# Will this change to a Trainium2 kernel pass its check?

The kernel runs 3 model parts in a row (amd135, samvit, qwen05) on the 8 cores of one Trainium2 chip. It is written with Tile and Bass and kept as a source tree under src/, which a build step joins into one file. The check builds it, runs it in the instruction-level simulator with the race detector on, and compares the outputs with a reference. The source before the change passes.

## The change

~~~diff
--- a/src/amd135/attend.py
+++ b/src/amd135/attend.py
@@ -1,6 +1,6 @@
 from src.amd135 import columns, scores
 from src.amd135.config import GROUPS, ORDER, WINDOWS
-from src.common import out, pe, softmax
+from src.common import out, softmax
 BEHIND = {(0, 0): [7], (0, 1): [8], (0, 2): [9], (0, 3): [10, 11], (1, 0): [12], (1, 1): [13], (1, 2): [14]}
 def unit(k, r, i):
     kind, j = ORDER[i]
@@ -11,7 +11,6 @@
     s = k.s
     k.pe.wait_ge(s.qt, r + 1)
     k.pe.wait_ge(s.va, r + 1)
-    pe.warm(k, 3, 10)
     for i in range(7):
         unit(k, r, i)
     late = []
--- a/src/amd135/columns.py
+++ b/src/amd135/columns.py
@@ -20,10 +20,11 @@
         for a in range(2):
             out = pair[:, 512 * a + base :][:, 0 : 2 * n]
             softmax.add_maxima(k, out, a, hd, t.mT[:, g, 32 * w :], n, 2)
-        for u in range(2):
-            for a, h in enumerate(HALVES):
-                out = pair[:, 512 * a + base + u * n :][:, 0:32]
-                last = add(pe, out, t.maskw[h, u], t.eye[h, 1, 0:32], stop=hd == 1 and u == 1)
+    for u in range(2):
+        for a, h in enumerate(HALVES):
+            out = pair[:, 512 * a :][:, 0 : 4 * n].rearrange("p (h u n) -> p h u n", h=2, u=2)[:, :, u, 0:32]
+            one = t.eye[h, 1, 0:32].unsqueeze(1).broadcast_to([64, 2, 32])
+            last = add(pe, out, t.maskw[h, u], one, stop=u == 1)
     last.then_inc(s.st, 1)
 def values(k, r, g, w):
     t, s, pe = k.t, k.s, k.pe
--- a/src/amd135/plan.py
+++ b/src/amd135/plan.py
@@ -1,6 +1,6 @@
 from src.amd135.config import LOADS
 from src.common.stream import blocks, chunks, rows
-WK, WV, WQ, WO = 0, 6, 12, 18
+WK, WQ, WV, WO = 0, 6, 12, 18
 def narrow(r, c):
     return LOADS * r + c // 8, 768 * (c % 8)
 def hidden(r, base, c):
@@ -10,9 +10,9 @@
 def loads(k, r):
     w = {n: rows(k.ins["amd135_w_" + n][r], 6) for n in ("q", "k", "v", "gate", "up")}
     wo, wd = chunks(k.ins["amd135_w_o"][r]), blocks(k.ins["amd135_w_down"][r], 512)
-    yield (0, w["k"]), (6 * 768, w["v"][:, 0:2])
-    yield (0, w["v"][:, 2:6]), (4 * 768, w["q"][:, 0:4])
-    yield (0, w["q"][:, 4:6]), (2 * 768, wo)
+    yield (0, w["k"]), (6 * 768, w["q"][:, 0:2])
+    yield (0, w["q"][:, 2:6]), (4 * 768, w["v"][:, 0:4])
+    yield (0, w["v"][:, 4:6]), (2 * 768, wo)
     for name in ("gate", "up"):
         for c in (0, 3):
             yield (0, w[name][:, c : c + 2]), (2 * 2048, w[name][:, c + 2 : c + 3])
--- a/src/amd135/qkv.py
+++ b/src/amd135/qkv.py
@@ -6,7 +6,7 @@
 def products(k, r):
     t, s, pe = k.t, k.s, k.pe
     ready = -1
-    for i, first in enumerate((WK, WV, WQ)):
+    for i, (first, pair) in enumerate(((WK, 0), (WQ, 2), (WV, 1))):
         for c in range(6):
             if i == 0 and c in (0, 3):
                 pe.wait_ge(s.ht, 4 * r + (1 if c == 0 else 2))
@@ -14,7 +14,7 @@
             if n > ready:
                 pe.wait_ge(s.ld[n % 10], 32 * (n // 10 + 1))
                 ready = n
-            last = wide(pe, t.pair(i), t.hT[:, c], row(k, n, at, 768), c == 0, c == 5)
+            last = wide(pe, t.pair(pair), t.hT[:, c], row(k, n, at, 768), c == 0, c == 5)
             if i == 1 and c in (2, 4):
                 keys_side(k, r, c // 2 - 1)
         last.then_inc(s.qkv, 1)
@@ -53,8 +53,11 @@
     v.wait_ge(s.hk, 8 * r)
     for g in range(PIECES):
         turn(k, 0, 0, 256 * g, 256 * g + 256, t.kr, 4 * r + g)
-    v.wait_ge(s.qkv, 3 * r + 3)
+    v.wait_ge(s.qkv, 3 * r + 2)
+    v.wait_ge(s.kr, 4 * r + 3)
     turn(k, 2, 1, 0, 768, t.qr, 4 * r + 3)
+    v.wait_ge(s.tk, 4 * r + 4)
+    v.tensor_copy(t.qT[:].rearrange("p c n -> p (c n)"), t.bank16(7)[:, 0:768]).then_inc(s.qt, 1)
 def leave(k, r):
     t, s, a = k.t, k.s, k.act
     a.wait_ge(s.rs, 2 * r + 1)
@@ -65,10 +68,7 @@
         a.wait_ge(s.tk, 4 * r + g + 1)
         dst = t.kT[:, 2 * g : 2 * g + 2].rearrange("p c n -> p (c n)")
         a.copy(dst, t.bank16(6 + g % 2)[:, 0:256]).then_inc(s.kt, 1)
-        if g == 1:
-            a.wait_ge(s.qkv, 3 * r + 2)
-            src = t.pair(1)[:, 0:768].rearrange("p (h e) -> p h e", e=64)
-            a.activation(t.vA[:, :, 0:64], src, ACT.Copy, scale=t.stat[:, 1:2]).then_inc(s.va, 1)
-    a.wait_ge(s.tk, 4 * r + 4)
-    a.copy(t.qT[:].rearrange("p c n -> p (c n)"), t.bank16(7)[:, 0:768]).then_inc(s.qt, 1)
+    a.wait_ge(s.qkv, 3 * r + 3)
+    src = t.pair(1)[:, 0:768].rearrange("p (h e) -> p h e", e=64)
+    a.activation(t.vA[:, :, 0:64], src, ACT.Copy, scale=t.stat[:, 1:2]).then_inc(s.va, 1)
 
--- a/src/common/consts.py
+++ b/src/common/consts.py
@@ -57,8 +57,10 @@
     for j, name in enumerate(("amd135_cos", "amd135_sin")):
         turn = ins[name][:, :].rearrange("(j r i) f -> r j i f", r=CORES, i=16)
         k.sp.dma_start(t.cs2[:, j], turn[k.me]).then_inc(s.lt, 16)
-    k.act.dma_start(t.tq[:], k.tab_rows[k.act.partition_id()]).then_inc(s.lm, 16)
-    k.act.dma_start(t.tabB[:], k.tab_keys[:, :].broadcast_to([P, 512])).then_inc(s.lm, 16)
+def load_masks(k):
+    t, s = k.t, k.s
+    k.sp.dma_start(t.tq[:], k.tab_rows[k.me]).then_inc(s.lm, 16)
+    k.sp.dma_start(t.tabB[:], k.tab_keys[:, :].broadcast_to([P, 512])).then_inc(s.lm, 16)
 def build_turns(k):
     t, s, v = k.t, k.s, k.dve
     v.wait_ge(s.lt, 32)
--- a/src/schedule.py
+++ b/src/schedule.py
@@ -37,7 +37,12 @@
     used = [None] * RING + plan.used(s, 0) + plan.used(s, 1)
     for r in range(LAYERS):
         n, loads = LOADS * r, list(plan.loads(k, r))
-        stream.fill_all(k, n, loads[0:3], used[n:])
+        stream.fill_all(k, n, loads[0:1], used[n:])
+        if r == 0:
+            consts.load_turns(k)
+        stream.fill_all(k, n + 1, loads[1:3], used[n + 1 :])
+        if r == 0:
+            consts.load_masks(k)
         k.sp.wait_ge(s.lv, 16 * r + 16)
         stream.fill_all(k, n + 3, loads[3:], used[n + 3 :])
         if r == 0:
@@ -61,7 +66,6 @@
     s = k.s
     tensors = k.used(AMD135) + [k.y0_all[:, :, :]]
     with k.tc.tile_critical(done=k.ended(tensors, (s.ep, s.ea, s.ev, s.eg, s.es))):
-        consts.load_turns(k)
         feed(k)
         for r in range(LAYERS):
             norm.rms(k, 2 * r, 2 * r, consts.gain(k, 6 * r), EPS)
~~~

## Review

The diff reorders the q, k and v products in src/amd135/qkv.py, swaps WQ and WV, and moves the vA and qT copies. This read asks which waits, banks and increments surround those copies in qkv.py.

~~~text
$ cat -n src/amd135/qkv.py | sed -n '1,75p'
1	from src.amd135.plan import WK, WQ, WV, narrow
2	from src.common.kinds import ACT, ALU, P
3	from src.common.pe import flips, wide
4	from src.common.stream import row
5	PIECES = 3
6	def products(k, r):
7	    t, s, pe = k.t, k.s, k.pe
8	    ready = -1
9	    for i, first in enumerate((WK, WV, WQ)):
10	        for c in range(6):
11	            if i == 0 and c in (0, 3):
12	                pe.wait_ge(s.ht, 4 * r + (1 if c == 0 else 2))
13	            n, at = narrow(r, first + c)
14	            if n > ready:
15	                pe.wait_ge(s.ld[n % 10], 32 * (n // 10 + 1))
16	                ready = n
17	            last = wide(pe, t.pair(i), t.hT[:, c], row(k, n, at, 768), c == 0, c == 5)
18	            if i == 1 and c in (2, 4):
19	                keys_side(k, r, c // 2 - 1)
20	        last.then_inc(s.qkv, 1)
21	        if i == 1:
22	            keys_side(k, r, 2)
23	    queries_side(k, r)
24	def keys_side(k, r, g):
25	    t, s = k.t, k.s
26	    k.pe.wait_ge(s.kr, 4 * r + g + 1)
27	    if g == 2:
28	        k.pe.wait_ge(s.kt, 3 * r + 1)
29	    flips(k.pe, t.bank16(6 + g % 2), t.kr, 2 * g, 2, t.eye[:, 0]).then_inc(s.tk, 1)
30	def queries_side(k, r):
31	    t, s = k.t, k.s
32	    k.pe.wait_ge(s.kr, 4 * r + 4)
33	    k.pe.wait_ge(s.kt, 3 * r + 2)
34	    flips(k.pe, t.bank16(7), t.qr, 0, 6, t.eye[:, 0]).then_inc(s.tk, 1)
35	def turn(k, bank, which, c0, c1, out, n):
36	    t, s, v = k.t, k.s, k.dve
37	    h = (c1 - c0) // 64
38	    quarter = lambda ap: ap.rearrange("p (h t e) -> p h t e", t=2, e=32)
39	    src, a, b = quarter(t.pair(bank)[:, c0:c1]), quarter(t.ra[:, c0:c1]), quarter(t.rb[:, c0:c1])
40	    cos = t.csr[:, 2 * which].unsqueeze(1).unsqueeze(1).broadcast_to([P, h, 2, 32])
41	    sin = t.csr[:, 2 * which + 1].unsqueeze(1).broadcast_to([P, h, 32])
42	    v.tensor_tensor(a, src, cos, ALU.mult)
43	    v.scalar_tensor_tensor(b[:, :, 0], src[:, :, 1], -1.0, sin, ALU.mult, ALU.mult)
44	    v.tensor_tensor(b[:, :, 1], src[:, :, 0], sin, ALU.mult).then_inc(s.rp, 1)
45	    v.wait_ge(s.rp, n + 1)
46	    v.tensor_tensor(out[:, c0:c1], t.ra[:, c0:c1], t.rb[:, c0:c1], ALU.add).then_inc(s.kr, 1)
47	def turns(k, r):
48	    t, s, v = k.t, k.s, k.dve
49	    v.wait_ge(s.rs, 2 * r + 1)
50	    v.tensor_scalar(t.csr[:], t.cs[:], t.stat[:, 1:2], None, ALU.mult).then_inc(s.cs, 1)
51	    v.wait_ge(s.qkv, 3 * r + 1)
52	    v.wait_ge(s.cs, r + 1)
53	    v.wait_ge(s.hk, 8 * r)
54	    for g in range(PIECES):
55	        turn(k, 0, 0, 256 * g, 256 * g + 256, t.kr, 4 * r + g)
56	    v.wait_ge(s.qkv, 3 * r + 3)
57	    turn(k, 2, 1, 0, 768, t.qr, 4 * r + 3)
58	def leave(k, r):
59	    t, s, a = k.t, k.s, k.act
60	    a.wait_ge(s.rs, 2 * r + 1)
61	    if r:
62	        a.wait_ge(s.lk, 48 * r)
63	        a.wait_ge(s.lv, 16 * r)
64	    for g in range(PIECES):
65	        a.wait_ge(s.tk, 4 * r + g + 1)
66	        dst = t.kT[:, 2 * g : 2 * g + 2].rearrange("p c n -> p (c n)")
67	        a.copy(dst, t.bank16(6 + g % 2)[:, 0:256]).then_inc(s.kt, 1)
68	        if g == 1:
69	            a.wait_ge(s.qkv, 3 * r + 2)
70	            src = t.pair(1)[:, 0:768].rearrange("p (h e) -> p h e", e=64)
71	            a.activation(t.vA[:, :, 0:64], src, ACT.Copy, scale=t.stat[:, 1:2]).then_inc(s.va, 1)
72	    a.wait_ge(s.tk, 4 * r + 4)
73	    a.copy(t.qT[:].rearrange("p c n -> p (c n)"), t.bank16(7)[:, 0:768]).then_inc(s.qt, 1)
~~~

In qkv.py, lines 25-34 wait on s.kr and s.kt, and lines 72-73 put the qT copy on act behind the line 62-63 waits; the diff moves it to dve. Hazards: qT overwritten early, keys landed late, masks with changed accumulation. This read of the diffed columns.py asks how the mask adds open and close the banks.

~~~text
$ cat -n src/amd135/columns.py | sed -n '1,70p'
1	from src.amd135.config import UNITS, first_unit
2	from src.common import softmax
3	from src.common.pe import add
4	HALVES = (slice(0, 64), slice(64, 128))
5	FIRST = (0, 0, 64, 96)
6	def scores(k, r, g, w):
7	    t, s, pe = k.t, k.s, k.pe
8	    m, n = 12 * r + 4 * g + w, 128 - 32 * w
9	    if w == 0:
10	        pe.wait_ge(s.kl, 6 * r + 2 * g + 2)
11	        pe.wait_ge(s.mxf, UNITS * r + first_unit("T", g) + 1)
12	    pair = softmax.open_columns(k, m)
13	    for hd in range(2):
14	        hp, base = 2 * g + hd, 2 * n * hd
15	        for u in range(2):
16	            for a, h in enumerate(HALVES):
17	                out = pair[:, 512 * a + base + u * n :][:, 0:n]
18	                kb = 2 * w + u
19	                add(pe, out, t.kt[h, hp, 128 * kb : 128 * kb + 128], t.qT[h, hp, 32 * w :], start=hd == 0 and u == 0)
20	        for a in range(2):
21	            out = pair[:, 512 * a + base :][:, 0 : 2 * n]
22	            softmax.add_maxima(k, out, a, hd, t.mT[:, g, 32 * w :], n, 2)
23	        for u in range(2):
24	            for a, h in enumerate(HALVES):
25	                out = pair[:, 512 * a + base + u * n :][:, 0:32]
26	                last = add(pe, out, t.maskw[h, u], t.eye[h, 1, 0:32], stop=hd == 1 and u == 1)
27	    last.then_inc(s.st, 1)
28	def values(k, r, g, w):
29	    t, s, pe = k.t, k.s, k.pe
30	    m, lo = 12 * r + 4 * g + w, FIRST[w]
31	    n = 128 - lo
32	    pe.wait_ge(s.ex, m + 1)
33	    if w == 0:
34	        pe.wait_ge(s.va, r + 1)
35	        pe.wait_ge((s.vr0, s.vr1)[r], 16)
36	        if 3 * r + g:
37	            pe.wait_ge(s.mi, 3 * r + g)
38	    for hd in range(2):
39	        for a in range(2):
40	            hl = 2 * hd + a
41	            v0 = 65 * (4 * g + hl)
42	            for u in range(2):
43	                at = (2 * hd + u) * n
44	                out = t.bank(3)[lo:128, 65 * hl : 65 * hl + 65]
45	                first, end = w == 0 and hl == 0 and u == 0, w == 3 and hl == 3 and u == 1
46	                last = add(pe, out, t.pT[:, m % 4, a, at : at + n], t.vg[:, 2 * w + u, v0 : v0 + 65], start=first, stop=end)
47	    last.then_inc(s.pvd, 1)
~~~

The diff names, among others, semaphores qt, va, kt, tk, kr, qkv, lm, lt, hk and lv. This grep asks for the lines in src/ that increment or wait on these, without lv and with rp added, to see which orders the moved copies took part in.

~~~text
$ grep -rnE '\bs\.(qt|va|kt|tk|kr|rp|qkv|lm|lt|hk)\b' src
src/samvit/swap.py:5:    k.pool.wait_ge(s.kt, 3 * ROUND + 1)
src/samvit/swap.py:7:    k.pool.wait_ge(s.va, ROUND + 1)
src/samvit/plan.py:22:    return [(s.qkv, 8), (s.qkv, 9), (s.o, 3)] + [(s.gu, 20)] * 3 + [(s.dn, 3)] * 3
src/samvit/attend.py:55:        pe.wait_ge(s.va, ROUND + 1)
src/samvit/attend.py:68:    k.pe.wait_ge(s.qt, ROUND + 1)
src/samvit/attend.py:70:    k.pe.wait_ge(s.va, ROUND + 1)
src/samvit/qkv.py:14:    turned(k, 0, WK).then_inc(s.qkv, 1)
src/samvit/qkv.py:20:    last.then_inc(s.qkv, 1)
src/samvit/qkv.py:22:    turned(k, 2, WQ).then_inc(s.qkv, 1)
src/samvit/qkv.py:37:    k.dve.wait_ge(s.qkv, 7)
src/samvit/qkv.py:38:    k.dve.tensor_tensor(t.kT[:], rows(0), over(B_K), ALU.add).then_inc(s.kt, 1)
src/samvit/qkv.py:39:    k.act.wait_ge(s.qkv, 8)
src/samvit/qkv.py:40:    k.act.copy(t.vA[:, :, 0:64], t.pair(1)[:, 0:768].rearrange("p (h e) -> p h e", e=64)).then_inc(s.va, 1)
src/samvit/qkv.py:41:    k.dve.wait_ge(s.qkv, 9)
src/samvit/qkv.py:42:    k.dve.scalar_tensor_tensor(t.qT[:], rows(2), 0.125, over(B_Q8), ALU.mult, ALU.add).then_inc(s.qt, 1)
src/schedule.py:45:            k.sp.wait_ge(s.qt, 1)
src/common/consts.py:59:        k.sp.dma_start(t.cs2[:, j], turn[k.me]).then_inc(s.lt, 16)
src/common/consts.py:60:    k.act.dma_start(t.tq[:], k.tab_rows[k.act.partition_id()]).then_inc(s.lm, 16)
src/common/consts.py:61:    k.act.dma_start(t.tabB[:], k.tab_keys[:, :].broadcast_to([P, 512])).then_inc(s.lm, 16)
src/common/consts.py:64:    v.wait_ge(s.lt, 32)
src/common/consts.py:70:    v.wait_ge(s.lm, 32)
src/common/consts.py:95:            k.sp.wait_ge(s.hk, 4)
src/common/consts.py:105:            k.pool.tensor_copy(out, t.hank32[0:32, :, 32 * i : 32 * i + 256]).then_inc(s.hk, 1)
src/common/consts.py:106:            k.pool.wait_ge(s.hk, 4 * a + i + 1)
src/common/consts.py:111:    k.pe.wait_ge(s.qt, 2)
src/amd135/plan.py:22:    return [(s.qkv, 3 * r + 2), (s.qkv, 3 * r + 3), (s.o, r + 1)] + [(s.gu, 8 * r + 8)] * 4 + [(s.dn, r + 1)] * 2
src/amd135/columns.py:34:        pe.wait_ge(s.va, r + 1)
src/amd135/attend.py:12:    k.pe.wait_ge(s.qt, r + 1)
src/amd135/attend.py:13:    k.pe.wait_ge(s.va, r + 1)
src/amd135/qkv.py:20:        last.then_inc(s.qkv, 1)
src/amd135/qkv.py:26:    k.pe.wait_ge(s.kr, 4 * r + g + 1)
src/amd135/qkv.py:28:        k.pe.wait_ge(s.kt, 3 * r + 1)
src/amd135/qkv.py:29:    flips(k.pe, t.bank16(6 + g % 2), t.kr, 2 * g, 2, t.eye[:, 0]).then_inc(s.tk, 1)
src/amd135/qkv.py:32:    k.pe.wait_ge(s.kr, 4 * r + 4)
src/amd135/qkv.py:33:    k.pe.wait_ge(s.kt, 3 * r + 2)
src/amd135/qkv.py:34:    flips(k.pe, t.bank16(7), t.qr, 0, 6, t.eye[:, 0]).then_inc(s.tk, 1)
src/amd135/qkv.py:44:    v.tensor_tensor(b[:, :, 1], src[:, :, 0], sin, ALU.mult).then_inc(s.rp, 1)
src/amd135/qkv.py:45:    v.wait_ge(s.rp, n + 1)
src/amd135/qkv.py:46:    v.tensor_tensor(out[:, c0:c1], t.ra[:, c0:c1], t.rb[:, c0:c1], ALU.add).then_inc(s.kr, 1)
src/amd135/qkv.py:51:    v.wait_ge(s.qkv, 3 * r + 1)
(50 lines in all)
~~~

The grep showed waits on qt and va at attend.py 12-13 and lm waited on at consts.py 70; the list was cut at 40 of 50 lines. This read of schedule.py, a diffed file, asks what order each engine runs and what sp blocks on around line 45.

~~~text
$ cat -n src/schedule.py | sed -n '1,80p'
1	from concourse import mybir
2	from src.amd135 import attend, finish, gather, mlp, plan, qkv
3	from src.amd135.config import EPS, LAYERS, LOADS
4	from src.common import consts, norm, out, pe, stream
5	from src.common.arena import RING
6	from src.common.kinds import BF, CORES, P
7	from src.qwen05 import begin, cache
8	from src.qwen05 import config as q_config
9	from src.qwen05 import finish as q_finish
10	from src.qwen05 import mix as q_mix
11	from src.qwen05 import mlp as q_mlp
12	from src.qwen05 import norm as q_norm
13	from src.qwen05 import out as q_out
14	from src.qwen05 import plan as q_plan
15	from src.qwen05 import qkv as q_qkv
16	from src.qwen05 import scores as q_scores
17	from src.samvit import attend as sam_attend
18	from src.samvit import config as sam_config
19	from src.samvit import finish as sam_finish
20	from src.samvit import mlp as sam_mlp
21	from src.samvit import plan as sam_plan
22	from src.samvit import qkv as sam_qkv
23	from src.samvit import swap
24	AMD135 = """ring kg vg kt eye mask maskw vecs cs csr x xb hT ra rb kr qr kT vA qT mE mL mT pT rs4 mix mixT sg hid hidT stat
25	xs brow hank turn mnew tabT vrow gains hank32 cs2 tq tabB kn"""
26	SAMVIT = "ring eye vecs brow hank x xb hT kT vA qT mE mT pT rs4 mix mixT hid hidT stat lnst xs kp vp kn kpos xq"
27	QWEN05 = """ring eye vecs turn ones ones32 mnew stat kpos xq pgh pgx yq qx qa qs qm qh qk qc qg qn vt ma mb mc nm d28 qw qwn rq qo
28	ph px sq hq yp ys yb yo"""
29	def first_meeting(k):
30	    t, nc = k.t, k.nc
31	    nc.gpsimd.memset(t.knock[:], 0.0)
32	    with k.tc.collective(replica_groups=[list(range(CORES))], shared_outs=[t.knocks[:]], sems=1) as cc:
33	        inc = cc.remote_dma_broadcast_einops(t.knocks[:], t.knock[:], remote_sem=cc.sems[0], repeat="R p f -> S p R f")
34	        cc.wait_inc(cc.sems[0], inc, acquire=[t.knocks[:]], block_collective=True)
35	def feed(k):
36	    s = k.s
37	    used = [None] * RING + plan.used(s, 0) + plan.used(s, 1)
38	    for r in range(LAYERS):
39	        n, loads = LOADS * r, list(plan.loads(k, r))
40	        stream.fill_all(k, n, loads[0:3], used[n:])
41	        k.sp.wait_ge(s.lv, 16 * r + 16)
42	        stream.fill_all(k, n + 3, loads[3:], used[n + 3 :])
43	        if r == 0:
44	            consts.load_later(k)
45	            k.sp.wait_ge(s.qt, 1)
46	            consts.load_bias(k)
47	    k.sp.wait_ge(s.pvd, 24)
48	    cache.load(k)
49	    n = sam_config.FIRST_LOAD
50	    stream.fill_all(k, n, list(sam_plan.loads(k))[0:3], used[n:])
51	def feed_more(k):
52	    s = k.s
53	    used, n = plan.used(s, 1)[2:] + sam_plan.used(s), sam_config.FIRST_LOAD + 3
54	    loads = list(sam_plan.loads(k))[3:]
55	    k.sp.wait_ge(s.lxa, 16)
56	    stream.fill_all(k, n, loads[0:3], used)
57	    k.sp.wait_ge(s.lpv, 16)
58	    stream.fill_all(k, n + 3, loads[3:], used[3:])
59	    stream.fill_all(k, q_config.FIRST_LOAD, q_plan.loads(k), used[6:])
60	def amd135(k):
61	    s = k.s
62	    tensors = k.used(AMD135) + [k.y0_all[:, :, :]]
63	    with k.tc.tile_critical(done=k.ended(tensors, (s.ep, s.ea, s.ev, s.eg, s.es))):
64	        consts.load_turns(k)
65	        feed(k)
66	        for r in range(LAYERS):
67	            norm.rms(k, 2 * r, 2 * r, consts.gain(k, 6 * r), EPS)
68	            if r == 0:
69	                consts.build_turns(k)
70	                pe.warm(k, 5, 10)
71	            qkv.products(k, r)
72	            qkv.turns(k, r)
73	            qkv.leave(k, r)
74	            (consts.build_masks, consts.build_later)[r](k)
75	            gather.keys_and_values(k, r)
76	            attend.emit(k, r)
77	            weight = lambda c, r=r: stream.row(k, *plan.narrow(r, plan.WO + c), 768)
78	            out.product(k, r, 0, weight)
79	            out.turn(k, r, 1)
80	            out.turned(k, r, 1)
~~~

Line 70 of consts.py holds a dve wait on s.lm and lines 59-61 hold the moved transfers. This read asks what is built from tq and tabB, which engine waits for it, and what line 111 waits on.

~~~text
$ cat -n src/common/consts.py | sed -n '40,119p'
40	        nc.scalar.dma_start(out, ins[name][:, :].rearrange("l (p c) -> p l c", c=6))
41	def build(k):
42	    nc, t = k.nc, k.t
43	    v = nc.vector
44	    v.tensor_copy(t.eye[:], t.tabA[:].rearrange("p (n f) -> p n f", n=3))
45	    v.tensor_copy(t.vecs[:, 0:24], t.gains[:, 0:24])
46	    v.tensor_copy(t.x[:], t.xb[:])
47	    nc.gpsimd.memset(t.stat[:, 15:16], -0.5)
48	    nc.gpsimd.memset(t.vA[:], 1.0)
49	    nc.gpsimd.memset(t.mE[:], 0.0)
50	    nc.gpsimd.memset(t.mT[:], 0.0)
51	    nc.gpsimd.memset(t.pT[:, 1], 0.0)
52	    nc.gpsimd.memset(t.ones[:], 1.0)
53	    nc.gpsimd.memset(t.ones32[:], 1.0)
54	    nc.gpsimd.memset(t.brow[:], 0.0)
55	def load_turns(k):
56	    t, s, ins = k.t, k.s, k.ins
57	    for j, name in enumerate(("amd135_cos", "amd135_sin")):
58	        turn = ins[name][:, :].rearrange("(j r i) f -> r j i f", r=CORES, i=16)
59	        k.sp.dma_start(t.cs2[:, j], turn[k.me]).then_inc(s.lt, 16)
60	    k.act.dma_start(t.tq[:], k.tab_rows[k.act.partition_id()]).then_inc(s.lm, 16)
61	    k.act.dma_start(t.tabB[:], k.tab_keys[:, :].broadcast_to([P, 512])).then_inc(s.lm, 16)
62	def build_turns(k):
63	    t, s, v = k.t, k.s, k.dve
64	    v.wait_ge(s.lt, 32)
65	    v.tensor_copy(t.cs[:, 0:2], t.cs2[:])
66	    v.tensor_scalar(t.cs[:, 2:4], t.cs2[:], 0.125, None, ALU.mult).then_inc(s.ct, 1)
67	    v.wait_ge(s.ct, 1)
68	def build_masks(k):
69	    t, s, v = k.t, k.s, k.dve
70	    v.wait_ge(s.lm, 32)
71	    v.tensor_scalar(t.mask[:], t.tabB[:].rearrange("p (r i) -> p r i", r=8), t.tq[:], NEG, ALU.is_gt, ALU.mult).then_inc(s.ct, 1)
72	    v.wait_ge(s.ct, 2)
73	    rows = t.mask[:, :, 0:32].rearrange("p r (u i) -> p u r i", u=2)
74	    v.tensor_copy(t.maskw[:].rearrange("p u (r i) -> p u r i", r=8), rows).then_inc(s.ct, 1)
75	    k.pe.wait_ge(s.ct, 3)
76	def load_later(k):
77	    t, s, ins, sp = k.t, k.s, k.ins, k.sp
78	    for name, col, n in GAINS:
79	        sp.dma_start(t.gains[:, col : col + n], ins[name][:].rearrange("(p c) -> p c", c=n)).then_inc(s.lc, 16)
80	    for name, _, row, n in CHUNKED:
81	        sp.dma_start(t.vrow[row : row + n, :], ins[name][:].rearrange("(n p) -> n p", p=P)).then_inc(s.lc, 16)
82	    for i, name in enumerate(("qwen05_cos", "qwen05_sin")):
83	        src = bass.AP(tensor=ins[name][:, :].tensor, offset=0, ap=[[32, 1], [0, 4], [1, 32]])
84	        dst = t.vrow[TURNS + i : TURNS + i + 1, :].rearrange("p (n e) -> p n e", n=4)
85	        sp.dma_start(dst, src).then_inc(s.lc, 16)
86	    sp.dma_start(t.tabT[:], k.tab_turn[:, :]).then_inc(s.lc, 16)
87	    for name, row, n in BROWS:
88	        sp.dma_start(t.brow[row : row + n, :], ins[name][:].rearrange("(n f) -> n f", f=768)).then_inc(s.lb, 16)
89	def load_bias(k):
90	    t, s = k.t, k.s
91	    parity = k.me % 2
92	    bias = k.ins["samvit_pos_bias"][:, :]
93	    for a in range(2):
94	        if a:
95	            k.sp.wait_ge(s.hk, 4)
96	        src = bass.AP(tensor=bias.tensor, offset=2047 * a + 896 - 128 * parity, ap=[[1, 32], [4094, 6], [1, 352]])
97	        k.sp.dma_start(t.hank32[0:32], src).then_inc(s.lh, 16)
98	def spread_bias(k):
99	    t, s = k.t, k.s
100	    k.pool.wait_ge(s.kl, 6)
101	    for a in range(2):
102	        k.pool.wait_ge(s.lh, 16 * a + 16)
103	        for i in range(4):
104	            out = t.hank[32 * i : 32 * i + 32, a]
105	            k.pool.tensor_copy(out, t.hank32[0:32, :, 32 * i : 32 * i + 256]).then_inc(s.hk, 1)
106	            k.pool.wait_ge(s.hk, 4 * a + i + 1)
107	def build_later(k):
108	    t, s, v = k.t, k.s, k.dve
109	    k.pe.wait_ge(s.lc, 16 * 14)
110	    columns = t.bank16(7)[:, 0:NROWS]
111	    k.pe.wait_ge(s.qt, 2)
112	    k.pe.transpose(columns, t.vrow[0:NROWS, :], t.eye[0:NROWS, 0, 0:NROWS]).then_inc(s.lv2, 1)
113	    v.wait_ge(s.lv2, 1)
114	    v.tensor_copy(t.vecs[:, 24:48], t.gains[:, 24:48])
115	    v.tensor_copy(t.vecs[:, 60:74], t.gains[:, 60:74])
116	    v.tensor_scalar(t.vecs[:, 48:54], columns[:, 0:6], 0.125, None, ALU.mult)
117	    v.tensor_copy(t.vecs[:, 54:60], columns[:, 6:12])
118	    v.tensor_copy(t.vecs[:, 74:NVEC], columns[:, 12:NROWS]).then_inc(s.lv2, 1)
119	    v.tensor_copy(t.turn[:], t.tabT[:].rearrange("p (n f) -> p n f", n=5))
~~~

The diff writes pair(2) second instead of third, so its earlier readers matter. This grep asks which lines of src/amd135 and elsewhere in src/ take a bank, bank16 or pair.

~~~text
$ grep -rnE '(bank|bank16|pair|octet|quad)\(' src
src/qwen05/mix.py:12:    sums, mixes = t.bank(0)[0:64, 0:28], t.bank(7)[0:64, 0:28]
src/qwen05/mix.py:30:    v.reciprocal(t.rq[0:64], t.bank(0)[0:64, 0:28]).then_inc(s.qd, 1)
src/qwen05/mix.py:36:            last = v.tensor_tensor(out, t.bank(7)[0:64, src], t.rq[0:64, src], ALU.mult)
src/qwen05/norm.py:10:    sums = t.bank(1)[:, 0:14]
src/qwen05/mlp.py:13:            out = t.bank(4 + i)[0:hn, 16 * j : 16 * j + 16].rearrange("p (r b) -> p r b", b=2)
src/qwen05/mlp.py:22:        last = k.act.activation(t.sq[0:rows, cols], t.bank(4)[0:rows, cols], ACT.Silu)
src/qwen05/mlp.py:26:        last = k.dve.tensor_tensor(t.hq[0:rows, cols], t.bank(5)[0:rows, cols], t.sq[0:rows, cols], ALU.mult)
src/qwen05/mlp.py:32:        out = t.bank(6)[:, 16 * m : 16 * m + 16]
src/qwen05/mlp.py:39:    k.dve.tensor_copy(t.yp[:], t.bank(6)[:, 0:112]).then_inc(s.qd, 1)
src/qwen05/finish.py:16:        last = k.pe.transpose(t.bank16(7)[0:16, 128 * c : 128 * c + 128], t.yb[:, c], t.eye[:, 0])
src/qwen05/finish.py:19:    src = t.bank16(7)[0:16, 0:896].rearrange("t (c p) -> t c p", c=CHUNKS)
src/qwen05/begin.py:5:    out = t.bank(0)[:, 0:14].rearrange("p (c b) -> p c b", b=2)
src/qwen05/cache.py:12:        bank = t.bank16(6 + bk % 2)
src/qwen05/cache.py:22:        (eng.copy if bk % 2 == 0 else eng.tensor_copy)(out, t.bank16(6 + bk % 2)[:, :]).then_inc(sem, 1)
src/qwen05/scores.py:14:                add(pe, t.bank(4 + a)[:, c : c + 7], t.kpos[h, bk, jp], q, start=bk == 0 and jp == 0)
src/qwen05/scores.py:16:        out = t.bank(4 + kv)[0:2, N : N + 14]
src/qwen05/scores.py:20:        last = add(pe, t.bank(4 + kv)[0:2, N : N + 14], t.eye[rows, 1, 0:2], t.mnew[rows, :], stop=True)
src/qwen05/scores.py:26:        src = t.bank(4 + a)[:, 0:N].rearrange("p (k j g) -> p k g j", k=4, j=8)
src/qwen05/scores.py:33:        new = t.bank(4 + kv)[0:2, N : N + 14].rearrange("p (g b) -> p b g", b=2)
src/qwen05/scores.py:37:    pe.matmul(t.bank(6)[0:28, 0:128], t.mc[:], t.eye[:, 0], start=True, stop=True).then_inc(s.qp, 1)
src/qwen05/scores.py:39:    v.tensor_reduce(t.nm[0:28], t.bank(6)[0:28, 0:128], X, ALU.max, negate=True).then_inc(s.qd, 1)
src/qwen05/scores.py:45:        out = t.bank(4 + a)[:, 0:N].rearrange("p (k j g) -> p k j g", k=4, j=8)
src/qwen05/scores.py:48:        last = add(pe, t.bank(4 + a)[0:2, N : N + 14].rearrange("p (g b) -> p g b", b=2), t.ones[0:28, 0:2], own, stop=True)
src/qwen05/scores.py:52:    both = t.pair(2)[:].rearrange("p (a n) -> p a n", a=2)
src/qwen05/qkv.py:11:        out = t.bank(2)[:, 2 * m : 2 * m + 2]
src/qwen05/qkv.py:21:    v.tensor_tensor(t.qk[:], t.bank(2)[:, 0:18].rearrange("p (m b) -> p m b", b=2), bias, ALU.add).then_inc(s.qd, 1)
src/qwen05/qkv.py:23:    bank = t.bank(3)
src/qwen05/out.py:9:    out = t.bank(2)[:, 0:14].rearrange("p (m b) -> p m b", b=2)
src/samvit/mlp.py:24:    wide(pe, t.pair(j % 2), bias(k, B_UP + j), t.brow, True, False)
src/samvit/mlp.py:29:        last = wide(pe, t.pair(j % 2), t.hT[:, c], row(k, n, at, 768), False, c == 5)
src/samvit/mlp.py:36:    flips(k.pe, t.bank16(6 + j % 2), t.hid[:, j % 2], 0, 6, t.eye[:, 0], 6).then_inc(s.th, 1)
src/samvit/mlp.py:40:        wide(pe, t.pair(2), bias(k, B_DOWN), t.brow, True, False)
src/samvit/mlp.py:46:        last = wide(pe, t.pair(2), t.hidT[:, c], row(k, n, at, 768), False, c == 23)
src/samvit/mlp.py:55:        a.activation(t.hid[:, j % 2], t.pair(j % 2)[:, 0:768], ACT.Gelu_apprx_tanh).then_inc(s.hid, 1)
src/samvit/mlp.py:61:        v.tensor_copy(dst, t.bank16(6 + j % 2)[:, 0:768]).then_inc(s.hT2, 1)
src/samvit/swap.py:6:    sends.to_pair(k, t.kp, t.kT[:].rearrange("p c n -> p (c n)"), s.pk, s.lpk)
src/samvit/swap.py:8:    sends.to_pair(k, t.vp, t.vA[:].rearrange("p h e -> p (h e)"), s.pv, s.lpv)
src/samvit/finish.py:11:    k.dve.tensor_tensor(t.xb[:], t.x[:], t.pair(2)[:, 0:768], ALU.add).then_inc(s.x, 1)
src/samvit/attend.py:28:    k.dve.tensor_copy(t.mT[0:66, g, :], t.bank(n % softmax.RING)[0:66, 0:128]).then_inc(s.mxf, 1)
src/samvit/attend.py:63:                out_ = t.bank(3)[:, 65 * hl : 65 * hl + 65]
(81 lines in all)
~~~

Closed by schedule.py 38-46 and consts.py 68-75: ring loads before the masks have no release wait for layer 0, while sp 45 waits on qt before hank32. Open: what memory hank32, tq, tabB, vrow and qT share. This read of the arena that schedule.py 5 imports asks for their placement.

~~~text
$ cat -n src/common/arena.py | sed -n '1,80p'
1	from concourse import mybir
2	from src.common.kinds import BF, F32, P
3	BYTES = {BF: 2, F32: 4}
4	RING, SLOT = 10, 6144
5	ROWS = [
6	    ("ring", [RING, SLOT], BF, None),
7	    ("kg", [8, 768], BF, None),
8	    ("vg", [8, 780], BF, None),
9	    ("kt", [6, 1024], BF, None),
10	    ("eye", [3, P], BF, None),
11	    ("mask", [8, 64], BF, None),
12	    ("maskw", [2, P], BF, None),
13	    ("vecs", [96], F32, None),
14	    ("brow", [768], BF, None),
15	    ("cs", [4, 32], F32, None),
16	    ("csr", [4, 32], F32, None),
17	    ("hank", [2, 6, 256], BF, None),
18	    ("turn", [5, P], BF, None),
19	    ("ones", [P], BF, None),
20	    ("ones32", [P], F32, None),
21	    ("mnew", [14], BF, None),
22	    ("tabT", [640], F32, None),
23	    ("vrow", [P], BF, None),
24	    ("gains", [76], BF, None),
25	    ("x", [768], F32, None),
26	    ("xb", [768], BF, None),
27	    ("hT", [6, P], BF, None),
28	    ("ra", [768], BF, None),
29	    ("rb", [768], BF, None),
30	    ("kr", [768], BF, None),
31	    ("qr", [768], BF, None),
32	    ("kT", [6, P], BF, None),
33	    ("vA", [12, 65], BF, None),
34	    ("qT", [6, P], BF, None),
35	    ("mE", [3, 66], BF, None),
36	    ("mL", [6], BF, None),
37	    ("mT", [3, P], BF, None),
38	    ("pT", [4, 2, 512], BF, None),
39	    ("rs4", [3, 4], F32, None),
40	    ("mix", [768], BF, None),
41	    ("mixT", [6, P], BF, None),
42	    ("sg", [2, 512], BF, "@pT"),
43	    ("hid", [2, 768], BF, "@pT+4096"),
44	    ("hidT", [24, P], BF, None),
45	    ("stat", [16], F32, None),
46	    ("lnst", [16], F32, None),
47	    ("hank32", [6, 352], BF, "@rb"),
48	    ("xs", [768], BF, "@qr"),
49	    ("kp", [2, 768], BF, "@kt"),
50	    ("vp", [2, 780], BF, "@kt+3072"),
51	    ("kn", [4, 1024], BF, "@kg"),
52	    ("kpos", [4, 8, P], BF, "@vg"),
53	    ("xq", [896], BF, "@ra"),
54	    ("pgh", [8, 14], BF, "@rb+256"),
55	    ("pgx", [8, 14], F32, "@rb+512"),
56	    ("yq", [8, 112], F32, "@kt"),
57	    ("qx", [7, 2], F32, "@pT"),
58	    ("qa", [7, 2], F32, "@pT+64"),
59	    ("qs", [7, 2], F32, "@pT+128"),
60	    ("qm", [8], F32, "@pT+192"),
61	    ("qh", [7, 2], BF, "@pT+256"),
62	    ("qk", [9, 2], BF, "@pT+320"),
63	    ("qc", [30], F32, "@pT+384"),
64	    ("qg", [14, 2], BF, "@pT+512"),
65	    ("qn", [2], BF, "@pT+576"),
66	    ("vt", [P], BF, "@pT+640"),
67	    ("ma", [28], F32, "@pT+896"),
68	    ("mb", [28], F32, "@pT+1024"),
69	    ("mc", [28], BF, "@pT+1152"),
70	    ("nm", [1], F32, "@pT+1216"),
71	    ("d28", [28], BF, "@pT+1280"),
72	    ("qw", [2, 224], BF, "@pT+1344"),
73	    ("qwn", [2, 14], BF, "@pT+2240"),
74	    ("rq", [28], F32, "@pT+2304"),
75	    ("qo", [7, 2], BF, "@pT+2432"),
76	    ("ph", [7, 2], BF, "@pT+2496"),
77	    ("px", [7, 2], F32, "@pT+2560"),
78	    ("sq", [80], BF, "@pT+2624"),
79	    ("hq", [80], BF, "@pT+2816"),
80	    ("yp", [112], F32, "@pT+3008"),
~~~

The bank list was cut at 40 of 81 lines and did not show the amd135 and common writers of pair(2). This grep narrows to src/common/norm.py and asks which lines there touch a bank or pair, define a function or wait.

~~~text
$ grep -rnE '(bank|bank16|pair)\(|^def |wait_ge|\.pe\b.*wait|softmax\.RING|^RING|^[A-Z]+ =' src/common/norm.py
3:def rms(k, n, need, gains, eps):
5:    k.act.wait_ge(s.x, need)
7:    k.dve.wait_ge(s.x, need)
11:        k.dve.wait_ge(s.tp, 2 * n + half + 1)
12:        src = t.bank16(6 + half)[:, 0:384].rearrange("p (c n) -> p c n", c=3)
15:def root(k, n, eps):
17:    k.pool.wait_ge(s.ss, n + 1)
19:    k.pool.wait_ge(s.st3, n + 1)
21:def turn(k, n):
23:    k.pe.wait_ge(s.xb, n + 1)
25:        flips(k.pe, t.bank16(6 + half), t.xb, 3 * half, 3, t.eye[:, 0], 6).then_inc(s.tp, 1)
26:def layer(k, n, i, need, gain, bias, eps):
28:    v.wait_ge(s.x, need)
33:    v.wait_ge(s.bn, 2 * i + 1)
35:    k.pool.wait_ge(s.bn, 2 * i + 2)
37:    k.pool.wait_ge(s.st3, n + 1)
39:    v.wait_ge(s.rs, n + 1)
44:            v.wait_ge(s.tp, 2 * n + c // 3 + 1)
45:        src = t.bank16(6 + c // 3)[:, 128 * (c % 3) :][:, 0:128]
~~~

columns.py 12 opens its pair through softmax.open_columns, and the diff changes where the stop flag falls. This read asks which banks it opens, what the pe waits for there, and how add_maxima accumulates.

~~~text
$ cat -n src/common/softmax.py | sed -n '1,80p'
1	from src.common.kinds import ACT, ALU, P, X
2	from src.common.pe import add
3	RING = 3
4	KEPT = 4
5	def open_unit(k, n):
6	    if n >= RING:
7	        k.pe.wait_ge(k.s.mxf, n - RING + 1)
8	    return k.t.bank(n % RING)
9	def row_maxima(k, n, out, per=1):
10	    k.dve.wait_ge(k.s.mx, n + 1)
11	    src = k.t.bank(n % RING).rearrange("p (h c) -> p h c", h=per)
12	    k.dve.tensor_reduce(out, src, X, ALU.max, negate=True).then_inc(k.s.mxf, 1)
13	def column(t, g, a, hd, count):
14	    at = 64 * a + hd
15	    return t.mE[:, g, at : at + count]
16	def flip_maxima(k, bank, g, n):
17	    eye = k.t.eye[:].rearrange("p n f -> p (n f)")[:, 0:128]
18	    for at in range(0, n, 128):
19	        width = min(128, n - at)
20	        last = add(k.pe, bank[0:66, at : at + width], k.t.mE[:, g], eye[:, 0:width], start=at == 0, stop=True)
21	    return last
22	def add_maxima(k, out, a, r, mT, n, copies):
23	    half = slice(64 * a, 64 * a + 64)
24	    one = k.t.eye[half, 1, r : r + 1].broadcast_to([64, P])
25	    rows = mT[half].unsqueeze(1).broadcast_to([64, copies, n])
26	    add(k.pe, out.rearrange("p (u n) -> p u n", u=copies), one, rows)
27	def weights(k, m, n, at=0):
28	    t, s = k.t, k.s
29	    k.act.wait_ge(s.st, m + 1)
30	    if m >= KEPT:
31	        k.act.wait_ge(s.pvd, m - KEPT + 1)
32	    src = t.pair(2 + m % 2)[:].rearrange("p (a n) -> p a n", a=2)[:, :, 0 : 4 * n].rearrange("p a (h n) -> p a h n", n=n)
33	    out = t.pT[:, m % KEPT, :, 0 : 4 * (n + at)].rearrange("p a (h n) -> p a h n", n=n + at)[:, :, :, at:]
34	    k.act.activation(out, src, ACT.Exp).then_inc(s.ex, 1)
35	def open_columns(k, m):
36	    if m >= 2:
37	        k.pe.wait_ge(k.s.ex, m - 1)
38	    return k.t.pair(2 + m % 2)
39	def mixed(k, gi, g, done):
40	    t, s = k.t, k.s
41	    k.dve.wait_ge(s.pvd, done)
42	    src = t.bank(3)[:, 0:260].rearrange("p (h e) -> p h e", e=65)
43	    k.dve.reciprocal(t.rs4[:, g].unsqueeze(2), src[:, :, 64:65]).then_inc(s.rv, 1)
44	    k.dve.wait_ge(s.rv, gi + 1)
45	    out = t.mix[:, 256 * g : 256 * g + 256].rearrange("p (h e) -> p h e", e=64)
46	    over = t.rs4[:, g].unsqueeze(2).broadcast_to([P, 4, 64])
47	    k.dve.tensor_tensor(out, src[:, :, 0:64], over, ALU.mult).then_inc(s.mi, 1)
~~~

arena.py 47 puts hank32 at rb; qt now follows the dve adds and tk 4, which closes its rb, kr and qr readers. softmax.py 35-38 gives pairs 2 and 3 to columns. The printed rows lack tq, tabB and cs2, so this read asks where those three lie.

~~~text
$ cat -n src/common/arena.py | sed -n '80,150p'
80	    ("yp", [112], F32, "@pT+3008"),
81	    ("ys", [112], F32, "@pT+3456"),
82	    ("yb", [7, 16], BF, "@pT+3904"),
83	    ("yo", [896], BF, "@pT+4160"),
84	    ("tabA", [384], F32, "@hidT"),
85	    ("tabB", [512], F32, "@hidT+1536"),
86	    ("tq", [1], F32, "@hidT+3584"),
87	    ("cs2", [2, 32], BF, None),
88	    ("knock", [16], BF, None),
89	    ("knocks", [8, 16], BF, None),
90	]
91	BANKS = 8
92	class Arena:
93	    def __init__(self, nc):
94	        size, at = {}, {}
95	        top = 0
96	        for name, shape, kind, place in ROWS:
97	            n = BYTES[kind]
98	            for d in shape:
99	                n *= d
100	            size[name] = n
101	            if place is None:
102	                at[name] = top
103	                top += -(-n // 64) * 64
104	            else:
105	                host, _, more = place[1:].partition("+")
106	                at[name] = at[host] + int(more or 0)
107	        base = -(-nc.sbuf_base // 64) * 64
108	        self.slab = nc.alloc_sbuf_tensor("arena", [P, top + base - nc.sbuf_base], mybir.dt.uint8)
109	        self.names = [row[0] for row in ROWS]
110	        for name, shape, kind, _ in ROWS:
111	            setattr(self, name, nc.alloc_sbuf_tensor_at(name, [P, *shape], kind, offset=base + at[name]))
112	        self.pairs = [nc.alloc_psum_tensor(f"pair{i}", [P, 1024], F32) for i in range(BANKS // 2)]
113	    def bank(self, i):
114	        return self.pairs[i // 2][:, 512 * (i % 2) : 512 * (i % 2) + 512]
115	    def bank16(self, i):
116	        return self.bank(i).bitcast(BF)
117	    def pair(self, i):
118	        return self.pairs[i]
~~~

schedule.py 75 runs gather.keys_and_values after the copies whose order changes, and sp 41 waits on lv. This read asks which engines send kT and vA, on which waits, and what raises kl, lk and lv.

~~~text
$ cat -n src/amd135/gather.py | sed -n '1,60p'
1	from src.amd135.config import PAIRS
2	from src.amd135.qkv import PIECES
3	from src.common import exchange
4	def keys_and_values(k, r):
5	    t, s = k.t, k.s
6	    if r:
7	        exchange.wait_credits(k, s.crd, r)
8	    for g in range(PIECES):
9	        k.pool.wait_ge(s.kt, 3 * r + g + 1)
10	        piece = t.kT[:, 2 * g : 2 * g + 2].rearrange("p c n -> p (c n)")
11	        exchange.gather(k, t.kg[:, :, 256 * g : 256 * g + 256], piece, s.ka[r][g], s.lk)
12	    k.pool.wait_ge(s.va, r + 1)
13	    exchange.gather_rows(k, t.vg, t.vA[:].rearrange("p h e -> p (h e)"), (s.vr0, s.vr1)[r], s.lv)
14	    in_order(k, r)
15	def in_order(k, r):
16	    t, s = k.t, k.s
17	    src = t.kg[:].rearrange("p r (h b i) -> p h b r i", h=PAIRS, b=8)
18	    for hp in range(PAIRS):
19	        if hp % 2 == 0:
20	            k.pool.wait_ge(s.ka[r][hp // 2], exchange.ARRIVED)
21	        out = t.kt[:, hp].rearrange("p (b r i) -> p b r i", b=8, r=8)
22	        k.pool.tensor_copy(out, src[:, hp]).then_inc(s.kl, 1)
23	def release(k, r):
24	    s = k.s
25	    k.pool.wait_ge(s.pvd, 12 * r + 12)
26	    exchange.give_credits(k, s.crd, s.crl)
~~~

attend.py 12-13 wait on qt and va, then the diff drops the warm-up. This read asks where row units and column scores first touch banks.

~~~text
$ cat -n src/amd135/attend.py | sed -n '1,60p'
1	from src.amd135 import columns, scores
2	from src.amd135.config import GROUPS, ORDER, WINDOWS
3	from src.common import out, pe, softmax
4	BEHIND = {(0, 0): [7], (0, 1): [8], (0, 2): [9], (0, 3): [10, 11], (1, 0): [12], (1, 1): [13], (1, 2): [14]}
5	def unit(k, r, i):
6	    kind, j = ORDER[i]
7	    if kind == "E" and j % 2 == 0:
8	        k.pe.wait_ge(k.s.ka[r][j // 2], 16)
9	    {"E": scores.early, "L": scores.late, "T": scores.flip}[kind](k, r, j)
10	def emit(k, r):
11	    s = k.s
12	    k.pe.wait_ge(s.qt, r + 1)
13	    k.pe.wait_ge(s.va, r + 1)
14	    pe.warm(k, 3, 10)
15	    for i in range(7):
16	        unit(k, r, i)
17	    late = []
18	    for g in range(GROUPS):
19	        for w in range(WINDOWS):
20	            columns.scores(k, r, g, w)
21	            for i in BEHIND.get((g, w), ()):
22	                unit(k, r, i)
23	            for job in late:
24	                columns.values(k, r, *job)
25	            late = [(g, w)]
26	        if g == 2:
27	            out.turn(k, r, 0)
28	    columns.values(k, r, *late[0])
29	    for i, (kind, j) in enumerate(ORDER):
30	        scores.maxima(k, r, kind, j)
31	        if i == 11:
32	            softmax.mixed(k, 3 * r, 0, 12 * r + 4)
33	    softmax.mixed(k, 3 * r + 1, 1, 12 * r + 8)
34	    out.turned(k, r, 0)
35	    softmax.mixed(k, 3 * r + 2, 2, 12 * r + 12)
36	    for g in range(GROUPS):
37	        for w in range(WINDOWS):
38	            softmax.weights(k, 12 * r + 4 * g + w, 128 - 32 * w, 32 if w == 1 else 0)
~~~

The body of pe.py was not shown, so add and warm stay unread; this weighs as a small open risk. The printed lines close the orders on qt, va, kr, tk and lm, and hank32 at rb. The question for the check is whether the reordered kernel passes.

## Verdict

1. The change makes Q the second product and V the third, moves the qT copy to dve, the vA copy behind the kT copies, merges mask adds, and moves table loads onto sp.
2. Ring: load 0 holds K and Q0-1, load 1 Q2-5 and V0-3, load 2 V4-5 and wo. plan.py 22 releases them at qkv 3r+2, 3r+3 and o, which matches the new order.
3. ra/rb: the wait on qkv 3r+3 formerly followed keys_side(2); the new dve wait on kr 4r+3 is explicit beside qkv 3r+2.
4. Waits: keys_side needs kr (from K only), and for g=2 kt 3r+1; queries_side needs kr 4r+4 and kt 3r+2. Act reaches both kt counts before its V wait, and dve waits for tk 4r+4 after the q turn, so no cycle appears.
5. Banks: attend.py 12-13 waits on qt and va, after the dve reads of bank 7 and the act reads of bank 6 and pair 1.
6. hank32 lies at rb over kr and qr; qt follows tk 4, hence their readers. qT's old readers precede tk 4r+4 on pe.
7. tabB and tq lie in hidT, apart from tabA; dve waits for lm 32, and sp issues them before its lv wait.
8. Mask adds cover the same columns, and stop still falls last. The heaviest risk is the merged add's shape, since pe.add was unread, as were the mlp's readers of pair 2; both likely hold.

Forecast: passes.

## The check

~~~text
tile_stack_amd135_samvit_qwen05.py: 42 modules, 1631 lines
Relative error of output 0 in the simulator: 5.981e-03
Relative error of output 1 in the simulator: 7.619e-03
Relative error of output 2 in the simulator: 8.322e-03
1 passed
~~~

## What the pass rests on

The check passed with relative errors 5.981e-03, 7.619e-03 and 8.322e-03. The new dve wait on kr 4r+3 orders the reads of ra and rb by the third key add before the q turn's writes. This grep asks what docs/ says about ordering between instructions on one engine.

~~~text
$ grep -rnE 'same engine|same-engine|pipelin|RaceCondition' docs
(library or docs, not printed)
~~~

The wait on tk 4r+4 crosses two engines and feeds attention. The question is how the kernel fails without it.

The wait on s.tk at 4r+4 holds the moved dve copy into qT until pe has flipped qr into bank 7. The pe flips come after the whole V product, while dve arrives straight after the q turn. Without the wait, dve reads bank 7 too early: in layer 0, norm.py 12 used columns 0-383 and the key flips 256, so columns 384-767 are likely unwritten. The read should fail as uninitialized, before the pe flips can race with it.

~~~diff
--- a/src/amd135/qkv.py
+++ b/src/amd135/qkv.py
@@ -56,7 +56,6 @@
     v.wait_ge(s.qkv, 3 * r + 2)
     v.wait_ge(s.kr, 4 * r + 3)
     turn(k, 2, 1, 0, 768, t.qr, 4 * r + 3)
-    v.wait_ge(s.tk, 4 * r + 4)
     v.tensor_copy(t.qT[:].rearrange("p c n -> p (c n)"), t.bank16(7)[:, 0:768]).then_inc(s.qt, 1)
 def leave(k, r):
     t, s, a = k.t, k.s, k.act
~~~

A bad read in layer 0: the simulator likely reports uninitialized bytes of pair3 read by the dve tensor_copy into qT; if those bytes count as written, a RaceCondition on the same bank.

~~~text
tile_stack_amd135_samvit_qwen05.py: 42 modules, 1630 lines
E   concourse.bass_interp.WorkerRaceCondition: Worker process crashed during simulation: 1 (exit code 1), 2 (exit code 1), 3 (exit code 1), 4 (exit code 1), 5 (exit code 1), 6 (exit code 1), 7 (exit code 1), 8 (exit code 1)
E   Worker 1 raised bass_rust.PsumBankConflict: PSUM bank conflict (core 0): DVE READ(pair3) and the earlier Activation READ(pair3) both use PSUM bank 7, partitions 0-31, and nothing orders them: the earlier instruction is Activation instruction #6 and engine DVE is only synchronized with Activation instructions through #4. Two engines may not access one 2048-byte PSUM bank within the same 32-partition quadrant at the same time, reads included and whether or not their bytes overlap (here partitions 0-127 on Activation and 0-127 on DVE): the bank is one single-ported RAM per partition and the hardware does not arbitrate. On trn2 the NEFF runs to completion and NRT reports TRAINIUM_NC_ERROR_TYPE_PSUM_COLLISION (NRT_EXEC_COMPLETED_WITH_ERR, code 1004), a colliding read can return corrupted data and a colliding Activation or DVE write is mostly dropped; measured for every pairing of a PE write, an Activation read or write and a DVE read or write in one block, clean across quadrants and across banks. Order the two with a semaphore wait, or put them on different banks. (neuron-cc's schedul
E   Prior Instruction I-411 : ACT TensorCopy wait:S[tk]>=2 out=[dt.bfloat16@timed_kernel/kT_120_set+256:[[768, 128], [1, 256]]] in=[dt.bfloat16@pair3_set+1024:[[2048, 128], [1, 256]]]  update:S[kt]++1 layer=timed_kernel
E   Current Instruction I-406 : DVE TensorCopy out=[dt.bfloat16@timed_kernel/qT_122_set:[[768, 128], [1, 768]]] in=[dt.bfloat16@pair3_set+1024:[[2048, 128], [1, 768]]]  update:S[qt]++1 layer=timed_kernel
E   Prior READ AP: PhysicalAccessPattern(ap=[[2048, 128], [1, 256]], offset=1024, dtype=dt.bfloat16, dynamic_ap_info=None, memref='pair3', memsetref='pair3_set', shape_register=None, bass_ap=None)
E   Current READ AP: PhysicalAccessPattern(ap=[[2048, 128], [1, 768]], offset=1024, dtype=dt.bfloat16, dynamic_ap_info=None, memref='pair3', memsetref='pair3_set', shape_register=None, bass_ap=None)
E   Prior Instruction Traceback:
E     File "test_sim_stack_amd135_samvit_qwen05.py", line 1161, in test_tile_stack_amd135_samvit_qwen05
E       _rtest()
E     File "test_sim_stack_amd135_samvit_qwen05.py", line 867, in test_tile_stack_amd135_samvit_qwen05
E       _ret = tile_stack_amd135_samvit_qwen05_kernel(tc, ins, outs)
E     File "src/main.py:13, in tile_stack_amd135_samvit_qwen05_kernel
E       schedule__run(common_ctx__Ctx(tc, ins, outs))
E     File "src/schedule.py:159, in schedule__run
E       schedule__amd135(k)
E     File "src/schedule.py:77, in schedule__amd135
E       amd135_qkv__leave(k, r)
E     File "src/amd135/qkv.py:69, in amd135_qkv__leave
E       a.copy(dst, t.bank16(6 + g % 2)[:, 0:256]).then_inc(s.kt, 1)
E   Current Instruction Traceback:
E     File "test_sim_stack_amd135_samvit_qwen05.py", line 1161, in test_tile_stack_amd135_samvit_qwen05
E       _rtest()
E     File "test_sim_stack_amd135_samvit_qwen05.py", line 867, in test_tile_stack_amd135_samvit_qwen05
E       _ret = tile_stack_amd135_samvit_qwen05_kernel(tc, ins, outs)
E     File "src/main.py:13, in tile_stack_amd135_samvit_qwen05_kernel
E       schedule__run(common_ctx__Ctx(tc, ins, outs))
E     File "src/schedule.py:159, in schedule__run
E       schedule__amd135(k)
E     File "src/schedule.py:76, in schedule__amd135
E       amd135_qkv__turns(k, r)
E     File "src/amd135/qkv.py:59, in amd135_qkv__turns
E       v.tensor_copy(t.qT[:].rearrange("p c n -> p (c n)"), t.bank16(7)[:, 0:768]).then_inc(s.qt, 1)
E   (The other workers' errors are in this exception's `raised`, and on stderr.)
1 failed
~~~

## Why

In src/amd135/qkv.py the copy from bank 7 into qT moves from act to dve, behind a wait on s.tk at 4r+4. The pe flips of qr that raise that count follow pe's wait on s.kt at 3r+2, raised by act's copy of bank 7 into kT. The wait thus orders dve after both the flips and act's read. Removing it gave PsumBankConflict between the dve read and act's read; the run stopped there, so it does not isolate the order after the flips, nor the new wait on s.kr.

The try weighed only unwritten columns and the flips; the reported conflict was with act's earlier read of bank 7, which nothing ordered.

In both passing versions the qT copy waited for tk at 4r+4; on dve without that wait, it conflicted with act's read.

Read before the verdict: src/amd135/qkv.py:1-75, src/amd135/columns.py:1-70, src/schedule.py:1-80, src/common/consts.py:40-119, src/common/arena.py:1-80, src/common/softmax.py:1-80, src/common/arena.py:80-150, src/amd135/gather.py:1-60, src/amd135/attend.py:1-60.
